# Will this change to a Trainium2 kernel pass its check?

The kernel runs 3 model parts in a row (aimv2, helium, llama1b) on the 8 cores of one Trainium2 chip. It is written with Tile and Bass and kept as a source tree under src/, which a build step joins into one file. The check builds it, runs it in the instruction-level simulator with the race detector on, and compares the outputs with a reference. The source before the change passes.

## The change

~~~diff
--- a/src/llama1b/project.py
+++ b/src/llama1b/project.py
@@ -16,10 +16,11 @@
     ss = A.f32(other)[0:16, 0:1]
     n = L.pe.up(nc.tensor.matmul(ss, A["l_s16"][:, :], A["l_ones"][:, :], start=True, stop=True))
     L.pe.hold(nc.scalar, n)
-    n = norms.root(nc, A, L, ss, A["l_rs"][:, :], 2048, config.EPS)
+    norms.root(nc, A, L, ss, A["l_rs"][:, :], 2048, config.EPS)
     R.free(other, L.act)
     bank = R.take(nc.tensor)
-    q = L.pe.up(pe.group(nc, A.f32(bank)[0:16, 0:384], ((A["l_h"][:, j, :], A["l_w"][:, j, :]) for j in range(16))))
+    L.pe.up(pe.group(nc, A.f32(bank)[0:16, 0:384], ((A["l_h"][:, j, :], A["l_w"][:, j, :]) for j in range(16))))
     L.ends(A, pe="l_h l_w l_s16 l_ones", act="l_rs eps")
-    return bank, q, n
+    L.pe.last(A.banks[bank])
+    return bank
 
--- a/src/llama1b/rope.py
+++ b/src/llama1b/rope.py
@@ -1,9 +1,7 @@
 from concourse import mybir
 from src.common import consts, evac
 ALU = mybir.AluOpType
-def turn(nc, A, L, R, bank, q, rs):
-    L.pe.hold(nc.vector, q)
-    L.act.hold(nc.vector, rs)
+def turn(nc, A, L, R, bank):
     psum, a, b = A.f32(bank)[0:16, :], A["l_a"], A["l_b"]
     x = psum[:, 0:320].rearrange("p (h c e) -> p h c e", h=5, c=2)
     def table(name, c):
--- a/src/llama1b/stages.py
+++ b/src/llama1b/stages.py
@@ -25,7 +25,10 @@
         projections.gain(nc, A, L)
 def project(K):
     with K.section("llama1b_project") as (nc, A, L, W, R):
-        rope.turn(nc, A, L, R, *projections.run(nc, A, L, R))
+        K.held = projections.run(nc, A, L, R)
+def turn(K):
+    with K.section("llama1b_rope") as (nc, A, L, W, R):
+        rope.turn(nc, A, L, R, K.held)
 def place(K):
     with K.section("llama1b_place") as (nc, A, L, W, R):
         rope.place(nc, A, L, R, 0)
--- a/src/schedule.py
+++ b/src/schedule.py
@@ -33,30 +33,29 @@
         helium.send(K, 0)
         aimv2.result(K, 0)
         aimv2.result(K, 1)
-        K.warm(8)
+        llama.keys(K, range(8))
+        K.warm(4)
         helium.project(K, 1)
         llama.merge(K)
         llama.gain(K)
-        llama.keys(K, range(0, 4))
         helium.turn(K, 1)
         llama.project(K)
-        llama.keys(K, range(4, 8))
-        K.warm(2)
-        llama.place(K)
         for i in (1, 2):
             helium.scores(K, i)
-        llama.scores(K)
         helium.divide(K, 1)
         helium.turn_weights(K, 1)
+        helium.divide(K, 2)
+        helium.mix(K, 1)
+        helium.turn_weights(K, 2)
+        helium.mix(K, 2)
+        llama.turn(K)
+        llama.place(K)
+        llama.scores(K)
         llama.exponents(K)
-        helium.divide(K, 2)
         llama.pairs(K, "V", (0,))
         llama.divide(K)
-        helium.mix(K, 1)
-        helium.turn_weights(K, 2)
         llama.turn_weights(K)
         llama.pairs(K, "V", (1,))
-        helium.mix(K, 2)
         llama.mix(K)
         helium.output(K, 0)
         store(K, outs[0][:, :].rearrange("(i p) n -> p i n", p=128), K.A["a_y0A"][:, :, :])
~~~

## Review

The diff moves the rope turn of llama1b behind helium's scores, divide and mix, and replaces the explicit holds by L.pe.last(A.banks[bank]). Starting from R.take, R.free and L.pe.last in the diff's hunks, where are the bank ring and the lane methods defined, and which places take or free a bank?

~~~text
$ grep -rnE 'R\.take|R\.free|def take|def free|\.last\(|def last|banks\b|def hold|def up\b|def ends|def section' src
src/aimv2/stages.py:83:def last_loads(K):
src/aimv2/norm.py:8:    L.dve.last(A["a_g2"])
src/aimv2/norm.py:20:    banks = []
src/aimv2/norm.py:22:        bank = R.take(nc.tensor)
src/aimv2/norm.py:25:        banks.append((bank, L.pe.up(last)))
src/aimv2/norm.py:26:    return banks
src/aimv2/norm.py:27:def gain(nc, A, L, R, i, banks):
src/aimv2/norm.py:28:    for g, (bank, at) in enumerate(banks):
src/aimv2/norm.py:34:        R.free(bank, L.dve)
src/aimv2/output.py:8:    bank = R.take(nc.tensor)
src/aimv2/output.py:14:    R.free(bank, L.act)
src/aimv2/output.py:15:    L.pe.last(A["a_xr"])
src/aimv2/output.py:18:    bank, ks = R.take(nc.tensor), slice(4 * g, 4 * g + 4)
src/aimv2/output.py:27:    R.free(bank, L.dve)
src/aimv2/output.py:36:    bank, width = R.take(nc.tensor), out.shape[1]
src/aimv2/output.py:41:    R.free(bank, L.act)
src/aimv2/output.py:50:    L.dve.last(A[f"a_hm{h}"])
src/aimv2/mlp.py:6:def up(nc, A, L, R, h, m):
src/aimv2/mlp.py:8:    banks = []
src/aimv2/mlp.py:10:        bank = R.take(nc.tensor)
src/aimv2/mlp.py:12:        banks.append((bank, L.pe.up(pe.group(nc, out, ((A[name][:, k, at:at + w], hT[:, :, k, :]) for k in range(8))))))
src/aimv2/mlp.py:14:    L.pe.hold(nc.scalar, banks[0][1])
src/aimv2/mlp.py:15:    n = L.act.up(nc.scalar.activation(out=sil, in_=A.f32(banks[0][0])[0:w, 0:256], func=ACT.Silu))
src/aimv2/mlp.py:16:    R.free(banks[0][0], L.act)
src/aimv2/mlp.py:17:    L.pe.hold(nc.vector, banks[1][1])
src/aimv2/mlp.py:19:    n = L.dve.up(nc.vector.tensor_tensor(out=A[f"a_hid{h}"][0:w, m, :], in0=sil, in1=A.f32(banks[1][0])[0:w, 0:256], op=ALU.mult))
src/aimv2/mlp.py:20:    R.free(banks[1][0], L.dve)
src/aimv2/mlp.py:22:        L.dve.last(A[f"a_hid{h}"], A[f"a_sil{h}"])
src/aimv2/mlp.py:26:        bank = R.take(nc.tensor)
src/aimv2/mlp.py:37:            R.free(bank, L.dve)
src/aimv2/mlp.py:41:            R.free(bank, L.act)
src/aimv2/mlp.py:42:    L.act.last(A[f"a_yp{h}{p}"])
src/aimv2/mlp.py:43:    L.dve.last(A[f"a_yp{h}{p}"])
src/aimv2/close.py:7:    bank, ks, part = R.take(nc.tensor), slice(4 * p, 4 * p + 4), A[f"a_rp{h}{p}"]
src/aimv2/close.py:13:    R.free(bank, L.dve)
src/aimv2/close.py:23:    L.dve.last(A[f"a_u{h}"])
src/aimv2/close.py:27:        bank = R.take(nc.tensor)
src/aimv2/close.py:35:        R.free(bank, L.dve if c else L.act)
src/aimv2/front.py:14:    first = qkv.banks(nc, R)
src/aimv2/front.py:23:    second = qkv.banks(nc, R)
(151 lines in all)
~~~

The listing was cut at 40 of 151 lines and did not show the definitions of take, free, last, hold or section. Those names come from the diff's hunks. In which files under src/common do these definitions stand?

~~~text
$ grep -rnE '^ *(def|class) |import ' src/common
src/common/kit.py:1:from contextlib import contextmanager
src/common/kit.py:2:from concourse.mybir import EngineType as E
src/common/kit.py:3:from src.common import arena, consts, exchange, lanes, pe, ring, stream
src/common/kit.py:6:class Kit:
src/common/kit.py:7:    def __init__(self, tc, ins, tables):
src/common/kit.py:16:    def exchanges(self):
src/common/kit.py:21:    def warm(self, count):
src/common/kit.py:25:    def section(self, name):
src/common/arena.py:1:from src.common import layout
src/common/arena.py:2:from src.common.dtypes import BF, F32
src/common/arena.py:4:def width(shape, dtype):
src/common/arena.py:9:class Arena:
src/common/arena.py:10:    def __init__(self, nc):
src/common/arena.py:13:    def place(self, name, shape, dtype=BF):
src/common/arena.py:18:    def plan(self, *tables):
src/common/arena.py:30:    def __getitem__(self, name):
src/common/arena.py:32:    def f32(self, b):
src/common/arena.py:34:    def bf16(self, b):
src/common/stream.py:1:class Stream:
src/common/stream.py:2:    def __init__(self, nc, A, lanes):
src/common/stream.py:5:    def open(self):
src/common/stream.py:8:    def load(self, name, src, part=None, key=None, queue=None):
src/common/stream.py:22:    def hold(self, engine, *keys):
src/common/lanes.py:1:from contextlib import contextmanager
src/common/lanes.py:2:class Lane:
src/common/lanes.py:3:    def __init__(self, home, name):
src/common/lanes.py:5:    def up(self, ins, by=1):
src/common/lanes.py:9:    def hold(self, engine, n):
src/common/lanes.py:13:    def last(self, *tensors):
src/common/lanes.py:15:class Lanes:
src/common/lanes.py:16:    def __init__(self, tc, loads):
src/common/lanes.py:20:    def ends(self, A, **names):
src/common/lanes.py:25:    def section(self, name):
src/common/evac.py:1:from concourse import mybir
src/common/evac.py:3:def copy(nc, L, on, out, in_, scale=1.0):
src/common/dtypes.py:1:from concourse import mybir
src/common/consts.py:1:import ml_dtypes
src/common/consts.py:2:import numpy as np
src/common/consts.py:3:from src.common.dtypes import BF, F32
src/common/consts.py:12:def table():
(71 lines in all)
~~~

The lane methods last, hold and section stand in src/common/lanes.py at lines 5 to 25; the listing ended before the ring that src/common/kit.py line 3 imports. The diff leans on L.pe.last where L.pe.hold stood. What do hold, last and a section enforce at run time, by wait or by declaration?

~~~text
$ cat -n src/common/lanes.py | sed -n '1,60p'
1	from contextlib import contextmanager
2	class Lane:
3	    def __init__(self, home, name):
4	        self.home, self.sem, self.n, self.seen = home, home.tc.alloc_semaphore(name), 0, {}
5	    def up(self, ins, by=1):
6	        ins.then_inc(self.sem, by)
7	        self.n += by
8	        return self.n
9	    def hold(self, engine, n):
10	        if n > self.seen.get(engine.engine, 0):
11	            engine.wait_ge(self.sem, n)
12	            self.seen[engine.engine] = n
13	    def last(self, *tensors):
14	        self.home.done.setdefault((self.sem, self.n), []).extend(t[:] for t in tensors)
15	class Lanes:
16	    def __init__(self, tc, loads):
17	        self.tc, self.done = tc, None
18	        self.pe, self.act, self.dve, self.pool = (Lane(self, n) for n in ("pe", "act", "dve", "pool"))
19	        self.loads = [Lane(self, f"load{i}") for i in range(loads)]
20	    def ends(self, A, **names):
21	        for lane, text in names.items():
22	            if text:
23	                getattr(self, lane).last(*(A[name] for name in text.split()))
24	    @contextmanager
25	    def section(self, name):
26	        lanes = [self.pe, self.act, self.dve, self.pool, *self.loads]
27	        for lane in lanes:
28	            lane.n, lane.seen = 0, {}
29	        self.done = {}
30	        with self.tc.tile_critical(name=name, done=self.done):
31	            yield
32	            for lane in lanes:
33	                if lane.n:
34	                    self.done.setdefault((lane.sem, lane.n), [])
35	        self.done = None
~~~

The bank returned by projections.run in the diff is taken with R.take, and src/common/kit.py line 3 imports a ring module, so src/common/ring.py is the likely home. What wait does take place before a bank is written again?

~~~text
$ cat -n src/common/ring.py | sed -n '1,60p'
1	class Ring:
2	    def __init__(self, A, banks):
3	        self.A, self.banks, self.at, self.credit = A, banks, 0, {}
4	    def open(self):
5	        self.credit = {}
6	    def take(self, engine):
7	        bank = self.banks[self.at % len(self.banks)]
8	        self.at += 1
9	        if bank in self.credit:
10	            lane, n = self.credit.pop(bank)
11	            lane.hold(engine, n)
12	        return bank
13	    def free(self, bank, lane):
14	        self.credit[bank] = (lane, lane.n)
15	        lane.last(self.A.banks[bank])
~~~

Lines 9 to 14 and 25 to 34 of lanes.py showed that hold is a semaphore wait and last only declares a completion point to tile_critical; ring.py lines 6 to 15 showed one cyclic pointer, with no refusal of a bank that has no credit. From kit.py's section and warm, which ring and which bank count do llama and helium share?

~~~text
$ cat -n src/common/kit.py | sed -n '1,60p'
1	from contextlib import contextmanager
2	from concourse.mybir import EngineType as E
3	from src.common import arena, consts, exchange, lanes, pe, ring, stream
4	RECEIVED = ("a_mixS", "a_hmT0", "a_hmT1", "a_rp00", "a_rp01", "a_rp10", "a_rp11", "a_uT0", "a_uT1", "a_y0A", "h_x20", "h_x21", "h_scoutA", "h_x3A",
5	            "h_mixA0", "h_mixA1", "h_mixA2", "h_y1A0", "h_y1A1", "h_y1A2", "l_rp")
6	class Kit:
7	    def __init__(self, tc, ins, tables):
8	        self.tc, self.nc, self.ins = tc, tc.nc, ins
9	        self.A = arena.Arena(self.nc)
10	        self.A.plan(*tables)
11	        self.table = self.nc.inline_tensor(consts.table(), "consts")
12	        self.L = lanes.Lanes(tc, 12)
13	        self.W, self.R = stream.Stream(self.nc, self.A, self.L), ring.Ring(self.A, range(7))
14	        self.X, self.pid, self.held = None, None, None
15	    @contextmanager
16	    def exchanges(self):
17	        ordered = {E.PE, E.DVE, E.Pool, E.SP}
18	        self.nc.gpsimd.memset(self.A["l_rp"][:, :], 0.0)
19	        with self.tc.manual_schedule(engines=ordered), exchange.opened(self.tc, [self.A[n][:] for n in RECEIVED], 48) as self.X:
20	            yield
21	    def warm(self, count):
22	        with self.section("warm") as (nc, A, L, W, R):
23	            pe.warm(nc, A, L, count)
24	    @contextmanager
25	    def section(self, name):
26	        with self.L.section(name):
27	            self.W.open()
28	            self.R.open()
29	            self.A.ready.clear()
30	            yield self.nc, self.A, self.L, self.W, self.R
~~~

kit.py line 13 showed one ring of 7 banks shared by every section, line 28 drops its credits at each section, and line 14 sets one K.held. The diff leaves a bank in K.held while helium's sections run. Which lines of helium take banks, and which src lines in that folder touch K.held?

~~~text
$ grep -rnE 'R\.take|K\.held' src/helium
src/helium/angles.py:8:        bank = R.take(nc.tensor)
src/helium/output.py:5:    bank = R.take(nc.tensor)
src/helium/output.py:17:    bank, x2 = R.take(nc.tensor), A["h_x21" if i else "h_x20"]
src/helium/rope.py:14:        bank = R.take(nc.tensor)
src/helium/attend.py:10:        bank = R.take(nc.tensor)
src/helium/attend.py:38:        blocks, bank = range(a, min(a + 4, m)), R.take(nc.tensor)
src/helium/attend.py:49:    bank = R.take(nc.tensor)
src/helium/qkv.py:5:    bank = R.take(nc.tensor)
src/helium/qkv.py:20:    bank, blocks = R.take(nc.tensor), (0,) if part == 0 else (1, 2)
~~~

The grep showed takes in src/helium/attend.py at lines 10, 38 and 49 and no use of K.held in that folder. The diff places helium.scores, divide, turn_weights and mix between the project and the turn. How many banks do these functions take for units 1 and 2, by their loops?

~~~text
$ cat -n src/helium/attend.py | sed -n '1,60p'
1	from concourse import mybir
2	from src.common import consts, evac, pe
3	ALU = mybir.AluOpType
4	ACT = mybir.ActivationFunctionType
5	X = mybir.AxisListType.X
6	def scores(nc, A, L, R, i, at):
7	    L.dve.hold(nc.tensor, at)
8	    n, tok, out = (i + 1) * 128, slice(i * 128, (i + 1) * 128), []
9	    for h in range(2):
10	        bank = R.take(nc.tensor)
11	        s = A.f32(bank)
12	        nc.tensor.matmul(s[:, 0:n], A["h_qr"][:, 1 + h, tok], A["h_qr"][:, 0, 0:n], start=True, stop=False)
13	        last = nc.tensor.matmul(s[:, tok], consts.get(A, "ident"), consts.get(A, "mask"), start=False, stop=True)
14	        out.append((bank, L.pe.up(last)))
15	    return out
16	def exponents(nc, A, L, R, i, banks):
17	    n, st = (i + 1) * 128, A[f"h_stat{i}"]
18	    for h, (bank, at) in enumerate(banks):
19	        s = A.f32(bank)[:, 0:n]
20	        L.pe.hold(nc.vector, at)
21	        m = L.dve.up(nc.vector.tensor_reduce(out=st[:, 0, h:h + 1], in_=s, axis=X, op=ALU.max, negate=True))
22	        L.dve.last(A.banks[bank])
23	        L.dve.hold(nc.scalar, m)
24	        L.act.up(nc.scalar.activation(out=A[f"h_p{i}"][:, h, :], in_=s, func=ACT.Exp, bias=st[:, 0, h:h + 1],
25	                                      accum_out=st[:, 1, h:h + 1]))
26	        R.free(bank, L.act)
27	def divide(nc, A, L, i):
28	    st = A[f"h_stat{i}"]
29	    r = L.dve.up(nc.vector.reciprocal(out=st[:, 2, :], in_=st[:, 1, :]))
30	    L.dve.hold(nc.vector, r)
31	    for h in range(2):
32	        p = A[f"h_p{i}"][:, h, :]
33	        L.dve.up(nc.vector.tensor_scalar(out=p, in0=p, scalar1=st[:, 2, h:h + 1], scalar2=None, op0=ALU.mult))
34	def turn(nc, A, L, R, i, at):
35	    L.dve.hold(nc.tensor, at)
36	    m, out = 2 * (i + 1), A[f"h_pT{i}"][:, :, :, :].rearrange("p j h t -> p (j h t)")
37	    for a in range(0, m, 4):
38	        blocks, bank = range(a, min(a + 4, m)), R.take(nc.tensor)
39	        n = L.pe.up(pe.turn(nc, [A.f32(bank)[:, (c - a) * 128:(c - a + 1) * 128] for c in blocks],
40	                            [A[f"h_p{i}"][:, c % 2, (c // 2) * 128:(c // 2) * 128 + 128] for c in blocks], consts.get(A, "ident")))
41	        on = "dve" if a else "act"
42	        L.pe.hold(nc.vector if a else nc.scalar, n)
43	        evac.copy(nc, L, on, out[:, a * 128:blocks[-1] * 128 + 128], A.f32(bank)[:, 0:len(blocks) * 128])
44	        R.free(bank, L.dve if a else L.act)
45	    return L.act.n, L.dve.n
46	def mix(nc, A, L, R, i, at, scout):
47	    L.act.hold(nc.tensor, at[0])
48	    L.dve.hold(nc.tensor, at[1])
49	    bank = R.take(nc.tensor)
50	    out = A.f32(bank)[:, 0:256].rearrange("p (h t) -> p h t", h=2)
51	    n = L.pe.up(pe.group(nc, out, ((A["h_v"][:, j, :], A[f"h_pT{i}"][:, j, :, :]) for j in range(i + 1))))
52	    on, lane = ("dve", L.dve) if scout else ("act", L.act)
53	    L.pe.hold(nc.vector if scout else nc.scalar, n)
54	    if scout:
55	        L.dve.up(nc.vector.tensor_copy(out=A["h_scout"][:, :, :], in_=out[:, :, 1:32:2]))
56	        L.dve.last(A["h_scout"])
57	    evac.copy(nc, L, on, A[f"h_mix{i}"][:, :, :], out)
58	    R.free(bank, lane)
59	    lane.last(A[f"h_mix{i}"])
~~~

attend.py lines 9-10 take 2 banks per scores, lines 36-38 take 1 bank for unit 1 (m=4) and 2 for unit 2 (m=6), line 49 takes 1 per mix. In what stage functions are these called and what, over the whole of src/, sets or reads K.held, which the diff keeps across them?

~~~text
$ grep -rnE 'K\.held|attend\.|def (scores|divide|turn_weights|mix|keys|place|turn|output)\b' src
src/aimv2/stages.py:23:def output(K):
src/aimv2/norm.py:17:def turn(nc, A, L, W, R, i, at):
src/aimv2/front.py:8:    def turn(i):
src/aimv2/front.py:29:    s = {i: attend.scores(nc, A, L, R, i) for i in (0, 1)}
src/aimv2/front.py:30:    e = {i: attend.exponents(nc, A, L, R, i, *s[i]) for i in (0, 1)}
src/aimv2/front.py:33:    s |= {i: attend.scores(nc, A, L, R, i) for i in (2, 3)}
src/aimv2/front.py:38:        m[i] = attend.mix(nc, A, L, i, mix[i // 2], c[i])
src/aimv2/front.py:40:        d = attend.divide(nc, A, L, i, e[i])
src/aimv2/front.py:42:            e[i + 2] = attend.exponents(nc, A, L, R, i + 2, *s[i + 2])
src/aimv2/front.py:43:        c[i] = attend.turn(nc, A, L, R, i, d, "dve" if i == 3 else "act")
src/aimv2/front.py:47:    attend.hand_over(nc, A, L, R, 0, mix[0], m[1])
src/aimv2/front.py:49:    attend.hand_over(nc, A, L, R, 1, mix[1], m[3])
src/aimv2/loads.py:14:def output(nc, A, W, ins, g):
src/aimv2/attend.py:2:def scores(nc, A, L, R, i):
src/aimv2/attend.py:13:def divide(nc, A, L, i, at):
src/aimv2/attend.py:15:def turn(nc, A, L, R, i, at, on):
src/aimv2/attend.py:26:def mix(nc, A, L, i, bank, at):
src/common/arena.py:13:    def place(self, name, shape, dtype=BF):
src/common/pe.py:7:def turn(nc, outs, ins, ident):
src/common/softmax.py:10:def divide(nc, L, p, stat, at):
src/build.py:181:    def place(name):
src/llama1b/stages.py:14:def keys(K, which):
src/llama1b/stages.py:29:def place(K):
src/llama1b/stages.py:32:def scores(K):
src/llama1b/stages.py:34:        K.held = scoring.run(nc, A, L, R)
src/llama1b/stages.py:37:        scoring.exponents(nc, A, L, R, *K.held)
src/llama1b/stages.py:38:def divide(K):
src/llama1b/stages.py:41:def turn_weights(K):
src/llama1b/stages.py:44:def mix(K):
src/llama1b/stages.py:47:def output(K):
src/llama1b/mix.py:2:def turn(nc, A, L, R):
src/llama1b/rope.py:4:def turn(nc, A, L, R, bank, q, rs):
src/llama1b/rope.py:22:def place(nc, A, L, R, at):
src/llama1b/cache.py:23:def turn(nc, A, L, R, a, on, at):
src/llama1b/scores.py:27:def divide(nc, A, L):
src/llama1b/loads.py:18:def output(nc, A, W, ins):
src/helium/stages.py:9:def turn(K, p):
src/helium/stages.py:14:def scores(K, i):
src/helium/stages.py:18:def divide(K, i):
src/helium/stages.py:22:def turn_weights(K, i):
(50 lines in all)
~~~

That list was cut at 40 of 50 lines; its shown K.held lines are 34 and 37 of src/llama1b/stages.py, and the first of helium's stage functions it shows is turn, at line 9 of src/helium/stages.py. Do scores, divide, turn_weights and mix there call the attend.py functions one for one, with any further taking of banks?

~~~text
$ cat -n src/helium/stages.py | sed -n '1,50p'
1	from src.helium import attend as attention
2	from src.helium import output as projection
3	from src.helium import qkv, rope
4	def project(K, p):
5	    with K.section(f"helium_qkv{p}") as (nc, A, L, W, R):
6	        for first in (0, 2):
7	            qkv.pair(nc, A, L, R, p, first, "dve" if first else "act")
8	        L.ends(A, pe=f"a_uT{p} h_fq h_fk h_fv", act="h_qb", dve="h_qb")
9	def turn(K, p):
10	    with K.section(f"helium_rope{p}") as (nc, A, L, W, R):
11	        rope.turn(nc, A, L, R, p, (0, 0))
12	        qkv.values(nc, A, L, R, p, 0)
13	        L.ends(A, pe="h_qb consts", act="h_v", dve="h_qb h_t2 h_qr h_csT")
14	def scores(K, i):
15	    with K.section(f"helium_scores{i}") as (nc, A, L, W, R):
16	        attention.exponents(nc, A, L, R, i, attention.scores(nc, A, L, R, i, 0))
17	        L.ends(A, pe="h_qr consts", act=f"h_p{i} h_stat{i}", dve=f"h_stat{i}")
18	def divide(K, i):
19	    with K.section(f"helium_divide{i}") as (nc, A, L, W, R):
20	        attention.divide(nc, A, L, i)
21	        L.ends(A, dve=f"h_p{i} h_stat{i}")
22	def turn_weights(K, i):
23	    with K.section(f"helium_turn{i}") as (nc, A, L, W, R):
24	        attention.turn(nc, A, L, R, i, 0)
25	        L.ends(A, pe=f"h_p{i} consts", act=f"h_pT{i}", dve=f"h_pT{i}" if i == 2 else "")
26	def mix(K, i):
27	    with K.section(f"helium_mix{i}") as (nc, A, L, W, R):
28	        attention.mix(nc, A, L, R, i, (0, 0), i == 0)
29	        L.ends(A, pe=f"h_v h_pT{i}")
30	    if i == 0:
31	        K.X.move(K.A["h_scoutA"][:, :, :, :], K.A["h_scout"][:, :, :], repeat="R p h t -> S p R h t")
32	    else:
33	        send(K, i)
34	def send(K, i):
35	    K.X.move(K.A[f"h_mixA{i}"][:, :, :, :], K.A[f"h_mix{i}"][:, :, :], repeat="R p h t -> S p R h t")
36	def scout(K):
37	    with K.section("helium_scout") as (nc, A, L, W, R):
38	        projection.scout(nc, A, L, R)
39	    K.X.move(K.A["h_x3A"][:, :, :, :], K.A["h_x3"][:, :, :], repeat="R p n t -> S p R n t")
40	def output(K, i):
41	    with K.section(f"helium_output{i}") as (nc, A, L, W, R):
42	        projection.block(nc, A, L, R, i)
43	    y1 = K.A[f"h_y1A{i}"]
44	    K.X.to_first(y1[:, :, :], lambda r: [(y1[:, r, :], K.A[f"h_y1{i}"][:, :])])
~~~

helium/stages.py lines 14-29 show that the scores stage calls scores and exponents of attend.py, that divide, turn_weights and mix call one function each, and that none takes a further bank: 2+2 takes for scores, 1 for turn 1, 1 for mix 1, 2 for turn 2, 1 for mix 2, so take 7 (turn 2, first chunk) comes round to K.held's bank. How does src/common/arena.py allocate banks, and does it give a second take a fresh tile?

~~~text
$ cat -n src/common/arena.py | sed -n '1,45p'
1	from src.common import layout
2	from src.common.dtypes import BF, F32
3	BASE = 16512
4	def width(shape, dtype):
5	    n = 2 if dtype == BF else 4
6	    for s in shape[1:]:
7	        n *= s
8	    return (n + 31) // 32 * 32
9	class Arena:
10	    def __init__(self, nc):
11	        self.nc, self.end, self.t, self.ready = nc, BASE, {}, {}
12	        self.banks = [nc.alloc_psum_tensor(f"bank{i}", (128, 512), F32) for i in range(8)]
13	    def place(self, name, shape, dtype=BF):
14	        t = self.nc.alloc_sbuf_tensor_at(name, tuple(shape), dtype, offset=self.end)
15	        self.end += width(shape, dtype)
16	        self.t[name] = t
17	        return t
18	    def plan(self, *tables):
19	        todo = {name: (shape, dtype) for table in tables for name, shape, dtype in table}
20	        for generations in layout.REGIONS:
21	            start = top = self.end
22	            for names in generations:
23	                self.end = start
24	                for name in names:
25	                    self.place(name, *todo.pop(name))
26	                top = max(top, self.end)
27	            self.end = top
28	        for name, (shape, dtype) in todo.items():
29	            self.place(name, shape, dtype)
30	    def __getitem__(self, name):
31	        return self.t[name]
32	    def f32(self, b):
33	        return self.banks[b][:, :]
34	    def bf16(self, b):
35	        return self.banks[b][:, :].bitcast(BF)
~~~

arena.py line 12 showed fixed PSUM tensors, so a second take gives the same memory under the same tensor; lines 20-27 place SBUF names of different generations at one offset by layout.REGIONS. Do generations there make l_ names of rope or of the moved keys share bytes with helium's h_p, h_pT or h_mix?

~~~text
$ cat -n src/common/layout.py | sed -n '1,60p'
1	REGIONS = (
2	    (("a_x", "a_hs", "a_hT", "a_wq", "a_wk", "a_wv", "a_qT", "a_kT", "a_v", "a_mixT"),
3	     ("a_sil0", "a_sil1", "a_hid0", "a_hid1", "l_K2", "l_V", "l_w")),
4	    (("a_p",), ("a_yp00", "a_yp01"), ("a_rows0",)),
5	    (("a_pT",), ("a_yp10", "a_yp11"), ("a_rows1",)),
6	    (("a_wo",), ("l_KT", "l_wo")),
7	    (("h_wq", "h_wk", "h_wv"),
8	     ("h_qb", "h_t2", "h_qr", "h_p0", "h_p1", "h_p2", "l_wk", "l_pT", "l_dg", "l_vx", "l_M", "l_kn", "l_a", "l_b")),
9	    (("l_K",), ("h_pT1", "h_pT2", "l_p")),
10	    (("a_wg", "a_wu", "a_wd"), ("l_V20", "l_V21", "l_yp", "l_qk", "l_v"), ("l_y2",)),
11	)
~~~

layout.py line 8 keeps h_p1, h_p2, l_a and l_b in one generation, so those do not share bytes; line 9 puts l_K under h_pT1 and h_pT2, and line 6 puts l_KT over a_wo. The diff runs keys earlier; which src lines load or use l_K, l_KT and psum, and in what schedule order?

~~~text
$ grep -rnE '"l_K"|l_K[ "]|l_KT|llama\.(keys|load|first|last|weights|cache|K|turn|project|place|merge|gain)|psum(,|\[)|R, K\.held|K\.warm|helium\.(project|turn)|aimv2\.(result|output|project)|a_wo' src
src/aimv2/stages.py:34:    K.warm(12)
src/aimv2/stages.py:44:        L.ends(A, pe="a_wo a_mixS a_sq ones consts", act="a_xrT a_x1 a_sq a_rs eps", dve="a_xrT a_x1 a_xg a_g a_rs")
src/aimv2/config.py:9:    ("a_wo", (128, 8, 1024), BF), ("a_wg", (128, 8, 352), BF), ("a_wu", (128, 8, 352), BF), ("a_wd", (128, 3, 1024), BF),
src/aimv2/output.py:21:        last = pe.group(nc, out[:, k * 64:(k + 1) * 64], ((A["a_wo"][:, h, 4 * g + k::8], A["a_mixS"][:, h, :]) for h in range(8)))
src/aimv2/loads.py:15:    W.load("a_wo", ins["aimv2_w_o"][g * 512:(g + 1) * 512, :].rearrange("(h p) n -> p h n", p=128),
src/aimv2/loads.py:16:           part=A["a_wo"][:, 4 * g:4 * g + 4, :], key=("a_wo", g))
src/schedule.py:13:        aimv2.output(K)
src/schedule.py:21:        K.warm(12)
src/schedule.py:22:        helium.project(K, 0)
src/schedule.py:23:        helium.turn(K, 0)
src/schedule.py:27:        helium.turn_weights(K, 0)
src/schedule.py:34:        aimv2.result(K, 0)
src/schedule.py:35:        aimv2.result(K, 1)
src/schedule.py:36:        K.warm(8)
src/schedule.py:37:        helium.project(K, 1)
src/schedule.py:38:        llama.merge(K)
src/schedule.py:39:        llama.gain(K)
src/schedule.py:40:        llama.keys(K, range(0, 4))
src/schedule.py:41:        helium.turn(K, 1)
src/schedule.py:42:        llama.project(K)
src/schedule.py:43:        llama.keys(K, range(4, 8))
src/schedule.py:44:        K.warm(2)
src/schedule.py:45:        llama.place(K)
src/schedule.py:50:        helium.turn_weights(K, 1)
src/schedule.py:56:        helium.turn_weights(K, 2)
src/schedule.py:57:        llama.turn_weights(K)
src/common/layout.py:6:    (("a_wo",), ("l_KT", "l_wo")),
src/common/layout.py:9:    (("l_K",), ("h_pT1", "h_pT2", "l_p")),
src/llama1b/config.py:8:    ("l_K", (128, 16, 4, 64), BF), ("l_V", (128, 16, 4, 64), BF), ("l_K2", (128, 8, 4, 2, 64), BF), ("l_V20", (128, 4, 4, 2, 64), BF),
src/llama1b/config.py:10:    ("l_KT", (128, 8, 512), BF), ("l_h", (128, 16, 16), BF), ("l_sq", (128, 16, 16), F32), ("l_s16", (128, 16), F32),
src/llama1b/rope.py:7:    psum, a, b = A.f32(bank)[0:16, :], A["l_a"], A["l_b"]
src/llama1b/rope.py:8:    x = psum[:, 0:320].rearrange("p (h c e) -> p h c e", h=5, c=2)
src/llama1b/rope.py:16:    v = L.dve.up(nc.vector.tensor_scalar(out=A["l_v"][:, :], in0=psum[:, 320:384], scalar1=A["l_rs"][:, :], scalar2=None, op0=ALU.mult))
src/llama1b/cache.py:31:    evac.copy(nc, L, on, A["l_KT"][:, a, :], out)
src/llama1b/cache.py:33:    lane.last(A["l_KT"])
src/llama1b/scores.py:11:    L.pe.up(pe.group(nc, A.f32(old)[0:64, :], ((q[a], A["l_KT"][:, a, :]) for a in range(8))))
src/llama1b/scores.py:12:    L.pe.last(A["l_Q"], A["l_kn"], A["l_KT"], A.banks[new], A.banks[old])
~~~

The grep showed rope.py lines 8 and 16 reading columns 0:320 and 320:384 of the held bank, aimv2.output (schedule.py line 13) ahead of keys, and l_KT written at cache.py line 31; it did not show what fills l_K or l_K2, nor the queue order, so that hazard stays open. Does the check report wrong values from the bank that turn 2 takes again?

## Verdict

1. The change splits the rope turn from llama.project, keeps its bank in K.held, puts helium's scores, divides, weight turns and mixes between, and moves all keys earlier.
2. Before, L.pe.hold and L.act.hold guarded q and l_rs inside one section, and no take came between. Now l_rs has its completion from L.ends and the bank from L.pe.last; lanes.py 13-14 and 30 hand these to tile_critical, which likely orders the accesses, so a race is unlikely.
3. Bank reuse: kit.py 13 gives one ring of 7 banks. ring.py 6-12 advances a pointer and waits only for a credit; kit.py 28 drops credits at each section. Nothing keeps the held bank out.
4. Takes after the held one, attend.py 10, 38, 49 and helium/stages.py 14-29: scores 1 and 2 take 2+2=4, turn 1 takes 1 (5), mix 1 takes 1 (6). The first chunk of turn 2 is take 7, the held bank. It writes four blocks of 128 columns, 512, over q, k and v.
5. rope.py 8 and 16 then read columns 0:320 and 320:384 of it: helium's weights. arena.py 12 makes banks fixed tensors, so the read likely passes as written memory and gives finite, wrong numbers.
6. l_a and l_b share no bytes with h_p1 or h_p2 (layout.py 8). l_KT follows a_wo's reader in order. Open: the writes of l_K and l_K2 against the earlier keys, and queue order; a deadlock there is weighed as less likely.
7. The bank overwrite weighs most: wrong values.

Forecast: wrong values.

## The check

~~~text
tile_stack_aimv2_helium_llama1b.py: 43 modules, 1432 lines
Relative error of output 0 in the simulator: 3.955e-03
Relative error of output 1 in the simulator: 6.542e-03
Relative error of output 2 in the simulator: 1.844e-01
E   AssertionError: relative error 1.843770e-01 > 2e-2 in output 2
E   assert 0.18437700896308168 < 0.02
1 failed
~~~

## Finding the cause

The check gave wrong values: output 2 has relative error 1.844e-01 against 2e-2, while outputs 0 and 1 stay at 3.955e-03 and 6.542e-03. From the diff's rope.py, which reads of the held bank does turn make, does it free the bank or take others, and does place do so?

~~~text
$ cat -n src/llama1b/rope.py | sed -n '1,45p'
1	from concourse import mybir
2	from src.common import consts, evac
3	ALU = mybir.AluOpType
4	def turn(nc, A, L, R, bank):
5	    psum, a, b = A.f32(bank)[0:16, :], A["l_a"], A["l_b"]
6	    x = psum[:, 0:320].rearrange("p (h c e) -> p h c e", h=5, c=2)
7	    def table(name, c):
8	        return A[name][:, c, :].unsqueeze(1).to_broadcast((16, 5, 32))
9	    for c in range(2):
10	        L.dve.up(nc.vector.scalar_tensor_tensor(out=a[:, :, c, :], in0=x[:, :, c, :], scalar=A["l_rs"][:, :], in1=table("l_cos", c),
11	                                                op0=ALU.mult, op1=ALU.mult))
12	        n = L.dve.up(nc.vector.scalar_tensor_tensor(out=b[:, :, c, :], in0=x[:, :, 1 - c, :], scalar=A["l_rs"][:, :],
13	                                                    in1=table("l_sin", c), op0=ALU.mult, op1=ALU.mult))
14	    v = L.dve.up(nc.vector.tensor_scalar(out=A["l_v"][:, :], in0=psum[:, 320:384], scalar1=A["l_rs"][:, :], scalar2=None, op0=ALU.mult))
15	    R.free(bank, L.dve)
16	    L.dve.hold(nc.vector, n)
17	    n = L.dve.up(nc.vector.tensor_tensor(out=A["l_qk"][:, :, :], in0=a[:, :, :, :].rearrange("p h c e -> p h (c e)"),
18	                                         in1=b[:, :, :, :].rearrange("p h c e -> p h (c e)"), op=ALU.add))
19	    L.ends(A, dve="l_a l_b l_rs l_cos l_sin l_qk l_v")
20	def place(nc, A, L, R, at):
21	    one = consts.get(A, "ident", 16)[:, 0:16]
22	    L.dve.hold(nc.tensor, at)
23	    bank = R.take(nc.tensor)
24	    ps = A.f32(bank)[0:64, :]
25	    for g in range(5):
26	        last = nc.tensor.matmul(ps[:, g * 16:(g + 1) * 16], A["l_qk"][:, g, :], one, start=True, stop=True)
27	    n = L.pe.up(last)
28	    other = R.take(nc.tensor)
29	    vx = A.f32(other)[0:64, 0:64]
30	    v = L.pe.up(nc.tensor.matmul(vx, consts.get(A, "rep", 16), A["l_v"][:, :], start=True, stop=True))
31	    heads = ps[:, 0:64].rearrange("p (g b two) -> p b g two", g=4, two=2)
32	    L.pe.hold(nc.vector, n)
33	    for par in range(2):
34	        rows = slice(64 * par, 64 * par + 64)
35	        block = A["l_Q"][rows, :].rearrange("p (a b) -> p a b", b=72)[:, :, 4 * par:4 * par + 4]
36	        L.dve.up(nc.vector.tensor_copy(out=block, in_=heads[:, :, :, par]))
37	    for par in range(2):
38	        n = L.dve.up(nc.vector.tensor_copy(out=A["l_kn"][64 * par:64 * par + 64, :], in_=ps[:, 64 + par:80:2]))
39	    R.free(bank, L.dve)
40	    L.pe.hold(nc.scalar, v)
41	    evac.copy(nc, L, "act", A["l_vx"][:, :, :], vx.unsqueeze(1).to_broadcast((64, 2, 64)))
42	    R.free(other, L.act)
43	    L.pe.last(A["l_qk"], A["l_v"], A["consts"])
44	    L.act.last(A["l_vx"])
45	    L.dve.last(A["l_Q"], A["l_kn"])
~~~

rope.py line 15 frees the held bank and lines 23 and 28 take banks only in place, a later section. The earlier grep printed src/llama1b/scores.py line 12 with two banks new and old. Do scores and exponents keep banks across other sections too, so that another K.held could be overwritten?

~~~text
$ cat -n src/llama1b/scores.py | sed -n '1,35p'
1	from concourse import mybir
2	from src.common import consts, pe
3	from src.llama1b import config
4	ALU = mybir.AluOpType
5	ACT = mybir.ActivationFunctionType
6	X = mybir.AxisListType.X
7	def run(nc, A, L, R):
8	    new, old = R.take(nc.tensor), R.take(nc.tensor)
9	    q = [A["l_Q"][:, a * 64:a * 64 + 64] for a in range(8)]
10	    pe.group(nc, A.f32(new)[0:64, 0:1], ((q[a], A["l_kn"][:, a:a + 1]) for a in range(8)))
11	    L.pe.up(pe.group(nc, A.f32(old)[0:64, :], ((q[a], A["l_KT"][:, a, :]) for a in range(8))))
12	    L.pe.last(A["l_Q"], A["l_kn"], A["l_KT"], A.banks[new], A.banks[old])
13	    return new, old
14	def exponents(nc, A, L, R, new, old):
15	    st, p, s, sn = A["l_stat"], A["l_p"], A.f32(old)[0:64, :], A.f32(new)[0:64, 0:1]
16	    L.dve.up(nc.vector.tensor_reduce(out=st[:, 0:1], in_=s, axis=X, op=ALU.max))
17	    L.dve.up(nc.vector.tensor_copy(out=st[:, 1:2], in_=sn))
18	    R.free(new, L.dve)
19	    L.dve.last(A.banks[old])
20	    L.dve.hold(nc.vector, L.dve.n)
21	    n = L.dve.up(nc.vector.tensor_scalar(out=st[:, 2:3], in0=st[:, 0:1], scalar1=st[:, 1:2], scalar2=-config.SCALE, op0=ALU.max, op1=ALU.mult))
22	    L.dve.hold(nc.scalar, n)
23	    L.act.up(nc.scalar.activation(out=p[:, :], in_=s, func=ACT.Exp, bias=st[:, 2:3], scale=config.SCALE, accum_out=st[:, 3:4]))
24	    R.free(old, L.act)
25	    L.act.up(nc.scalar.activation(out=st[:, 4:5], in_=st[:, 1:2], func=ACT.Exp, bias=st[:, 2:3], scale=config.SCALE))
26	    L.ends(A, act="l_p l_stat", dve="l_stat")
27	def divide(nc, A, L):
28	    st, p, one = A["l_stat"], A["l_p"], consts.get(A, "ident", 64)[:, 0:64]
29	    L.dve.hold(nc.vector, L.dve.up(nc.vector.tensor_tensor(out=st[:, 5:6], in0=st[:, 3:4], in1=st[:, 4:5], op=ALU.add)))
30	    L.dve.hold(nc.vector, L.dve.up(nc.vector.reciprocal(out=st[:, 6:7], in_=st[:, 5:6])))
31	    L.dve.up(nc.vector.tensor_scalar(out=p[:, :], in0=p[:, :], scalar1=st[:, 6:7], scalar2=None, op0=ALU.mult))
32	    L.dve.last(p)
33	    L.dve.up(nc.vector.tensor_scalar(out=A["l_dg"][:, :], in0=one, scalar1=st[:, 4:5], scalar2=st[:, 6:7], op0=ALU.mult, op1=ALU.mult))
34	    L.ends(A, dve="l_stat l_dg consts")
~~~

src/llama1b/scores.py also needs the sections around it: the earlier grep printed K.held at lines 34 and 37 of src/llama1b/stages.py. Which stage functions stand between those two lines?

~~~text
$ cat -n src/llama1b/stages.py | sed -n '1,60p'
1	from src.llama1b import cache, loads
2	from src.llama1b import mix as mixing
3	from src.llama1b import output as projection
4	from src.llama1b import project as projections
5	from src.llama1b import rope
6	from src.llama1b import scores as scoring
7	def constants(K):
8	    with K.section("llama1b_constants") as (nc, A, L, W, R):
9	        cache.constants(nc, A, L)
10	def pairs(K, which, halves=(0, 1)):
11	    with K.section("llama1b_pairs") as (nc, A, L, W, R):
12	        for c in halves:
13	            cache.pairs(nc, A, L, W, which, c)
14	def keys(K, which):
15	    with K.section("llama1b_keys") as (nc, A, L, W, R):
16	        for a in which:
17	            cache.turn(nc, A, L, R, a, "act", 0)
18	def merge(K):
19	    with K.section("llama1b_merge") as (nc, A, L, W, R):
20	        cache.angles(nc, A, L, W)
21	        for which in ("k", "v"):
22	            cache.merge(nc, A, L, W, which)
23	def gain(K):
24	    with K.section("llama1b_gain") as (nc, A, L, W, R):
25	        projections.gain(nc, A, L)
26	def project(K):
27	    with K.section("llama1b_project") as (nc, A, L, W, R):
28	        K.held = projections.run(nc, A, L, R)
29	def turn(K):
30	    with K.section("llama1b_rope") as (nc, A, L, W, R):
31	        rope.turn(nc, A, L, R, K.held)
32	def place(K):
33	    with K.section("llama1b_place") as (nc, A, L, W, R):
34	        rope.place(nc, A, L, R, 0)
35	def scores(K):
36	    with K.section("llama1b_scores") as (nc, A, L, W, R):
37	        K.held = scoring.run(nc, A, L, R)
38	def exponents(K):
39	    with K.section("llama1b_exponents") as (nc, A, L, W, R):
40	        scoring.exponents(nc, A, L, R, *K.held)
41	def divide(K):
42	    with K.section("llama1b_divide") as (nc, A, L, W, R):
43	        scoring.divide(nc, A, L)
44	def turn_weights(K):
45	    with K.section("llama1b_turn") as (nc, A, L, W, R):
46	        mixing.turn(nc, A, L, R)
47	def mix(K):
48	    with K.section("llama1b_mix") as (nc, A, L, W, R):
49	        mixing.run(nc, A, L, R)
50	def output(K):
51	    with K.section("llama1b_output") as (nc, A, L, W, R):
52	        projection.parts(nc, A, L, R, 0)
53	    K.X.to_first(K.A["l_rp"][:, :], lambda r: [(K.A["l_rp"][16 * r:16 * r + 16, :], K.A["l_yp"][:, :])])
54	def total(K):
55	    with K.section("llama1b_total") as (nc, A, L, W, R):
56	        projection.total(nc, A, L, R, projection.residual(nc, A, L, R))
~~~

The order of the changed sections follows from the diff's hunk in src/schedule.py. Which sections stand between llama.project, llama.turn, llama.scores and llama.exponents in the changed file?

~~~text
$ cat -n src/schedule.py | sed -n '1,75p'
1	from src.aimv2 import config as a_config
2	from src.aimv2 import stages as aimv2
3	from src.common import consts, kit
4	from src.helium import config as h_config
5	from src.helium import stages as helium
6	from src.llama1b import config as l_config
7	from src.llama1b import stages as llama
8	def run(tc, ins, outs):
9	    K = kit.Kit(tc, ins, (consts.TENSORS, a_config.TENSORS, h_config.TENSORS, l_config.TENSORS))
10	    with K.exchanges():
11	        aimv2.attention(K)
12	        llama.constants(K)
13	        aimv2.output(K)
14	        aimv2.first_up(K)
15	        aimv2.down(K, 0, 0)
16	        aimv2.down(K, 0, 1)
17	        aimv2.second_up(K)
18	        aimv2.last_loads(K)
19	        aimv2.down(K, 1, 0)
20	        aimv2.down(K, 1, 1)
21	        K.warm(12)
22	        helium.project(K, 0)
23	        helium.turn(K, 0)
24	        helium.scores(K, 0)
25	        helium.divide(K, 0)
26	        aimv2.rows(K, 0)
27	        helium.turn_weights(K, 0)
28	        helium.mix(K, 0)
29	        aimv2.close(K)
30	        aimv2.rows(K, 1)
31	        llama.pairs(K, "K")
32	        helium.scout(K)
33	        helium.send(K, 0)
34	        aimv2.result(K, 0)
35	        aimv2.result(K, 1)
36	        llama.keys(K, range(8))
37	        K.warm(4)
38	        helium.project(K, 1)
39	        llama.merge(K)
40	        llama.gain(K)
41	        helium.turn(K, 1)
42	        llama.project(K)
43	        for i in (1, 2):
44	            helium.scores(K, i)
45	        helium.divide(K, 1)
46	        helium.turn_weights(K, 1)
47	        helium.divide(K, 2)
48	        helium.mix(K, 1)
49	        helium.turn_weights(K, 2)
50	        helium.mix(K, 2)
51	        llama.turn(K)
52	        llama.place(K)
53	        llama.scores(K)
54	        llama.exponents(K)
55	        llama.pairs(K, "V", (0,))
56	        llama.divide(K)
57	        llama.turn_weights(K)
58	        llama.pairs(K, "V", (1,))
59	        llama.mix(K)
60	        helium.output(K, 0)
61	        store(K, outs[0][:, :].rearrange("(i p) n -> p i n", p=128), K.A["a_y0A"][:, :, :])
62	        store_block(K, outs, 0)
63	        llama.output(K)
64	        helium.output(K, 1)
65	        helium.output(K, 2)
66	        store_block(K, outs, 1)
67	        llama.total(K)
68	        store_block(K, outs, 2)
69	        store(K, outs[2][:, :], K.A["l_y2"][:, :])
70	def store(K, out, src):
71	    with K.tc.If(K.pid == 0):
72	        K.nc.sync.dma_start(out=out, in_=src)
73	def store_block(K, outs, i):
74	    store(K, outs[1][i * 128:(i + 1) * 128, :], K.A[f"h_y1A{i}"][:, :, :].rearrange("p r n -> p (r n)"))
~~~

schedule.py lines 52-54 put place, scores and exponents next to one another, so the second K.held (stages.py lines 37 and 40) has no taker between; the held bank of lines 42-51 has nine. src/llama1b/stages.py line 17 leads keys to cache.turn: does it read anything that merge, now later, would have to write first?

~~~text
$ cat -n src/llama1b/cache.py | sed -n '1,70p'
1	from src.common import consts, evac, pe
2	def constants(nc, A, L):
3	    L.pool.up(nc.gpsimd.memset(A["l_Q"][:, :], 0.0))
4	    L.pool.up(nc.gpsimd.memset(A["l_ones"][:, :], 1.0))
5	    L.pool.last(A["l_Q"], A["l_ones"])
6	def angles(nc, A, L, W):
7	    W.hold(nc.gpsimd, ("l_cs", 0), ("l_cs", 1))
8	    for c in range(2):
9	        L.pool.up(nc.gpsimd.tensor_copy(out=A["l_cos"][:, c, :], in_=A["l_cs"][:, 0, :]))
10	        L.pool.up(nc.gpsimd.tensor_scalar_mul(A["l_sin"][:, c, :], A["l_cs"][:, 1, :], 1.0 if c else -1.0))
11	    L.pool.last(A["l_cs"], A["l_cos"], A["l_sin"])
12	def merge(nc, A, L, W, which):
13	    W.hold(nc.vector, "l_w" + which)
14	    at = 256 if which == "k" else 320
15	    L.dve.up(nc.vector.tensor_copy(out=A["l_w"][:, :, at:at + 64], in_=A["l_w" + which][:, :, :]))
16	    L.dve.last(A["l_w"], A["l_w" + which])
17	def pairs(nc, A, L, W, which, c):
18	    W.hold(nc.vector, ("l_" + which, 2 * c), ("l_" + which, 2 * c + 1))
19	    out = A["l_K2"][:, 4 * c:4 * c + 4, :, :, :] if which == "K" else A[f"l_V2{c}"][:, :, :, :, :]
20	    src = A["l_" + which][:, 8 * c:8 * c + 8, :, :].rearrange("p (a two) j e -> p a two j e", two=2)
21	    L.dve.up(nc.vector.tensor_copy(out=out.rearrange("p a j two e -> p a two j e"), in_=src))
22	    L.dve.last(A["l_" + which], A["l_K2" if which == "K" else f"l_V2{c}"])
23	def turn(nc, A, L, R, a, on, at):
24	    L.dve.hold(nc.tensor, at)
25	    bank = R.take(nc.tensor)
26	    out = A.f32(bank)
27	    n = L.pe.up(pe.turn(nc, [out[:, j * 128:(j + 1) * 128] for j in range(4)],
28	                        [A["l_K2"][:, a, j, :, :].rearrange("p two e -> p (two e)") for j in range(4)], consts.get(A, "ident")))
29	    lane = L.dve if on == "dve" else L.act
30	    L.pe.hold(nc.vector if on == "dve" else nc.scalar, n)
31	    evac.copy(nc, L, on, A["l_KT"][:, a, :], out)
32	    R.free(bank, lane)
33	    lane.last(A["l_KT"])
34	    L.pe.last(A["l_K2"], A["consts"])
~~~

cache.py shows what keys reads at its turn; what remains is where a held bank can be kept out of reach. arena.py line 12 allocates 8 banks and kit.py line 13 gives the ring 7. Which lines of src use the bank outside that ring?

~~~text
$ grep -rnE 'banks\[7\]|f32\(7\)|bf16\(7\)|BANK|range\(7\)|\b7\b' src
src/common/kit.py:13:        self.W, self.R = stream.Stream(self.nc, self.A, self.L), ring.Ring(self.A, range(7))
src/common/pe.py:1:SPARE = 7
src/llama1b/scores.py:30:    L.dve.hold(nc.vector, L.dve.up(nc.vector.reciprocal(out=st[:, 6:7], in_=st[:, 5:6])))
src/llama1b/scores.py:31:    L.dve.up(nc.vector.tensor_scalar(out=p[:, :], in0=p[:, :], scalar1=st[:, 6:7], scalar2=None, op0=ALU.mult))
src/llama1b/scores.py:33:    L.dve.up(nc.vector.tensor_scalar(out=A["l_dg"][:, :], in0=one, scalar1=st[:, 4:5], scalar2=st[:, 6:7], op0=ALU.mult, op1=ALU.mult))
~~~

kit.py line 13 and pe.py line 1 showed banks 0 to 6 in the ring and SPARE = 7 outside it; cache.py lines 27-31 show keys reading l_K2 and consts, which merge (line 15) does not write. Each section likely frees its own banks in between. Does keeping the held bank out of the ring until rope.turn frees it bring output 2 under 2e-2?

The message names output 2 alone, relative error 1.844e-01 against 2e-2. Line 42 of src/schedule.py (llama.project) leaves its bank in K.held, and line 51 (llama.turn) reads it. Between them the change puts helium's sections, whose takes run: scores 1 and 2 take 2+2=4, turn 1 takes 1 (5), mix 1 takes 1 (6), turn 2 takes 2 (7 and 8), mix 2 takes 1 (9). The ring has 7 banks (kit.py line 13), and take in ring.py waits only on credits, so the seventh take, the first chunk of turn 2, is the held bank. attend.py line 39 then writes 4 x 128 = 512 columns over the projection, and rope.py lines 9 to 14 read helium's weights as q, k and v. The new place of the rope turn, the added llama.turn line in src/schedule.py, set it off.

~~~diff
--- a/src/common/ring.py
+++ b/src/common/ring.py
@@ -1,9 +1,11 @@
 class Ring:
     def __init__(self, A, banks):
-        self.A, self.banks, self.at, self.credit = A, banks, 0, {}
+        self.A, self.banks, self.at, self.credit, self.kept = A, banks, 0, {}, None
     def open(self):
         self.credit = {}
     def take(self, engine):
+        if self.banks[self.at % len(self.banks)] == self.kept:
+            self.at += 1
         bank = self.banks[self.at % len(self.banks)]
         self.at += 1
         if bank in self.credit:
@@ -11,6 +13,8 @@
             lane.hold(engine, n)
         return bank
     def free(self, bank, lane):
+        if bank == self.kept:
+            self.kept = None
         self.credit[bank] = (lane, lane.n)
         lane.last(self.A.banks[bank])
 
--- a/src/llama1b/stages.py
+++ b/src/llama1b/stages.py
@@ -25,7 +25,7 @@
         projections.gain(nc, A, L)
 def project(K):
     with K.section("llama1b_project") as (nc, A, L, W, R):
-        K.held = projections.run(nc, A, L, R)
+        K.held = R.kept = projections.run(nc, A, L, R)
 def turn(K):
     with K.section("llama1b_rope") as (nc, A, L, W, R):
         rope.turn(nc, A, L, R, K.held)
~~~

The check likely passes: turn 2 skips the kept bank and takes the next one, llama.turn reads the projection, and output 2 falls under 2e-2 while outputs 0 and 1 stay near 3.955e-03 and 6.542e-03. The order of the sections in src/schedule.py stays as the change set it.

~~~text
tile_stack_aimv2_helium_llama1b.py: 43 modules, 1436 lines
Relative error of output 0 in the simulator: 3.955e-03
Relative error of output 1 in the simulator: 6.542e-03
Relative error of output 2 in the simulator: 7.873e-03
1 passed
~~~

The fix was run again with one part left out at a time (lines of the changed kernel):
- src/common/ring.py:3: needed; without it: E   AttributeError: 'common_ring__Ring' object has no attribute 'kept'
- src/common/ring.py:7: needed; without it: E   AssertionError: relative error 1.843770e-01 > 2e-2 in output 2
- src/common/ring.py:14: not needed, the check passes without it.
- src/llama1b/stages.py:28: needed; without it: E   AssertionError: relative error 1.843770e-01 > 2e-2 in output 2

What is left of the fix, which passes:

~~~diff
--- a/src/common/ring.py
+++ b/src/common/ring.py
@@ -1,9 +1,11 @@
 class Ring:
     def __init__(self, A, banks):
-        self.A, self.banks, self.at, self.credit = A, banks, 0, {}
+        self.A, self.banks, self.at, self.credit, self.kept = A, banks, 0, {}, None
     def open(self):
         self.credit = {}
     def take(self, engine):
+        if self.banks[self.at % len(self.banks)] == self.kept:
+            self.at += 1
         bank = self.banks[self.at % len(self.banks)]
         self.at += 1
         if bank in self.credit:
--- a/src/llama1b/stages.py
+++ b/src/llama1b/stages.py
@@ -25,7 +25,7 @@
         projections.gain(nc, A, L)
 def project(K):
     with K.section("llama1b_project") as (nc, A, L, W, R):
-        K.held = projections.run(nc, A, L, R)
+        K.held = R.kept = projections.run(nc, A, L, R)
 def turn(K):
     with K.section("llama1b_rope") as (nc, A, L, W, R):
         rope.turn(nc, A, L, R, K.held)
~~~

## Why

The change puts helium's sections between llama.project and llama.turn while the projection stays in a PSUM bank of the seven-bank ring (src/common/kit.py line 13). Ring.take advances cyclically and waits only for a recorded credit, and each section starts with the credits emptied. Helium's takes in between count 4 for scores, 1 for turn 1 and 1 for mix 1, so the first chunk of turn 2 is the seventh and gets the same bank. It writes 512 columns there before rope.turn reads columns 0:384. Output 2 failed at 1.844e-01, passed at 7.873e-03 with the kept bank skipped, and failed at 1.843770e-01 without the skip. Which take overwrites first rests on the count. In these runs output 2 held where no take returned the projection's bank before rope.turn read it, and failed where one did.

Read before the verdict: src/common/lanes.py:1-60, src/common/ring.py:1-60, src/common/kit.py:1-60, src/helium/attend.py:1-60, src/helium/stages.py:1-50, src/common/arena.py:1-45, src/common/layout.py:1-60.
